# Will this change to a Trainium2 kernel pass its check?

The kernel runs 3 model parts in a row (granite350, mixerl, yuan) on the 8 cores of one Trainium2 chip. It is written with Tile and Bass and kept as a source tree under src/, which a build step joins into one file. The check builds it, runs it in the instruction-level simulator with the race detector on, and compares the outputs with a reference. The source before the change passes.

## The change

~~~diff
--- a/src/granite350/order.py
+++ b/src/granite350/order.py
@@ -29,7 +29,7 @@
     def first():
         mixer_fold.scale(S, nc, k)
         S.pool.wait(S.dve, S.dve.n)
-        blank(S, nc, k.y.y0, *k.y.y2)
+        blank(S, nc, k.y.y0)
     with k.beats.section("granite_early") as S:
         mlp.early(S, nc, k, (first, lambda: fold.scale(S, nc, k, 0)))
     ex.pair(g.got[mlp.rows(mlp.EARLY, True), :], g.part[mlp.rows(mlp.EARLY, False), :])
--- a/src/granite350/plan.py
+++ b/src/granite350/plan.py
@@ -30,8 +30,8 @@
         xs=[at(cell, f"xs{e}", [128, 8, 64]) for e, cell in enumerate(("xo", "part"))],
         xr=[ar.place(f"g_xr{e}", [128, 8, 64], BF, RECV + 28736 + 1024 * e) for e in range(2)],
         xT=[at("hT", "xT0", [128, 8, 128]), at("qT", "xT1", [128, 8, 128], at=2048)],
-        got=ar.place("g_got", [128, 1024], BF, RECV + 30784),
-        fr=ar.place("g_fr", [128, 1], F32, RECV + 32832),
+        got=ar.place("g_got", [128, 1024], BF, RECV),
+        fr=ar.place("g_fr", [128, 1], F32, RECV + 30784),
         fo=at("small2", "fo", [128, 1], F32, 448),
         sg=[at("p", f"sg{i}", [128, 512], F32, 2048 * i) for i in range(2)],
         hid=[at("mixN", f"hid{i}", [128, 512], at=1024 * i) for i in range(2)],
--- a/src/mixerl/channels.py
+++ b/src/mixerl/channels.py
@@ -3,7 +3,7 @@
 from src.common.types import ACT, BF, F32
 from src.mixerl import config as C
 from src.yuan import fold as yuan_fold
-NORM_BANKS = (4, 5, 0)
+NORM_BANKS = (4, 5, 4)
 def factors(S, nc, k):
     m, c = k.m, k.consts
     for j in range(C.TILES):
@@ -55,28 +55,26 @@
 def first(S, nc, k):
     m, c, ar = k.m, k.consts, k.arena
     k.hT_ready = {}
-    scaled = [yuan_fold.scale(S, nc, k, i) for i in (2, 3)]
+    scaled = yuan_fold.scale(S, nc, k, 3)
     factors(S, nc, k)
     norm(S, nc, k, C.FIRST)
+    S.dve.wait(S.act, scaled)
+    yuan_fold.add(S, nc, k, 3)
     up(S, nc, k, C.FIRST)
-    S.pe.wait(S.act, k.gelu_done[0])
-    norm(S, nc, k, C.LAST)
-    S.dve.wait(S.act, scaled[1])
-    for i in (2, 3):
-        yuan_fold.add(S, nc, k, i)
     for j in C.FIRST:
         down(S, nc, k, j)
     k.gelu_done = []
-    S.leave(S.pe, m.hT, c.ident, c.zeros, k.stream.tiles["m_up"], *ar.pairs[0:2], *m.hj)
+    S.leave(S.pe, m.hT, c.ident, c.zeros, k.stream.tiles["m_up"], *ar.pairs[0:2], *m.hj[0:2])
     S.leave(S.act, m.hT, m.gc, m.b_up, *ar.pairs[0:2])
-    S.leave(S.dve, m.x2full, m.hT, m.small, *ar.pairs[0:2], *m.hj)
+    S.leave(S.dve, m.x2full, m.hT, m.small, *ar.pairs[0:2], *m.hj[0:2])
     S.leave(S.pool, m.small, c.half)
 def last(S, nc, k):
-    m, ar = k.m, k.arena
-    k.hT_ready = {j: (S.act, 0) for j in C.LAST}
+    m, c, ar = k.m, k.consts, k.arena
+    norm(S, nc, k, C.LAST)
     up(S, nc, k, C.LAST)
     k.gelu_done = []
     nc.scalar.preload_act_table(ACT.Silu)
-    S.leave(S.pe, m.hT, m.gc, k.stream.tiles["m_up"], *ar.pairs[0:2])
+    S.leave(S.pe, m.hT, m.gc, c.ident, k.stream.tiles["m_up"], *ar.pairs[0:3], m.hj[2])
     S.leave(S.act, m.gc, m.b_up, *ar.pairs[0:2])
+    S.leave(S.dve, m.x2full, m.hT, m.small, m.hj[2], ar.pairs[2])
 
--- a/src/mixerl/order.py
+++ b/src/mixerl/order.py
@@ -24,6 +24,7 @@
     yuan_fold.section(k, 1, 2)
     with section("granite_late_down") as S:
         mlp.late_down(S, nc, k)
+    yuan_fold.section(k, 2, 3)
     ex.pair(g.got[mlp.rows(mlp.LATE, True), :], g.part[mlp.rows(mlp.LATE, False), :])
     warm.waiting(k, 6, 12)
     k.stream.batch("y_in6", sent=(m.x2b,))
@@ -32,15 +33,12 @@
     for j in C.FIRST:
         ex.scatter(m.got[j], m.part[j])
     k.stream.batch("y_in7", sent=m.part[0:2])
-    yuan_fold.section(k, 4, 6)
     with section("mixer_last") as S:
         channels.last(S, nc, k)
+    yuan_fold.section(k, 4, 5)
     warm.waiting(k, 7, 8)
-    with section("granite_late_output") as S:
-        mlp.output(S, nc, k, mlp.LATE)
-    for j in C.FIRST:
-        with section(f"mixer_output{j}") as S:
-            output.run(S, nc, k, j)
+    with section("mixer_output") as S:
+        output.first(S, nc, k)
     ex.gather_rows(m.y1[0], m.y1o[0])
     with section("yuan_pad") as S:
         yuan_hidden.pad_weights(S, nc, k)
@@ -48,6 +46,8 @@
     with section("mixer_down2") as S:
         channels.down(S, nc, k, 2)
     ex.scatter(m.got[2], m.part[2])
-    yuan_fold.section(k, 6, 8)
+    yuan_fold.section(k, 5, 8)
+    with section("granite_late_output") as S:
+        mlp.output(S, nc, k, mlp.LATE)
     warm.waiting(k, 7, 20)
 
--- a/src/mixerl/output.py
+++ b/src/mixerl/output.py
@@ -1,8 +1,18 @@
 from src.common import reduce
-def run(S, nc, k, j, bank=6):
+from src.common.types import ALU
+def first(S, nc, k, bank=6):
     m, c, ar = k.m, k.consts, k.arena
-    out = m.y1o[0][:, j, :] if j < 2 else m.y1o[1][:]
-    reduce.run(S, nc, c.ident, ar.bank(bank)[:, 0:128], [m.got[j][:, q, :] for q in range(8)], m.x2[:, j, :], out)
-    S.leave(S.pe, m.got[j], c.ident, ar.pairs[bank // 2])
-    S.leave(S.dve, m.x2, m.y1o[j // 2], ar.pairs[bank // 2])
+    out = ar.bank(bank)[:, 0:256]
+    for j in range(2):
+        for q in range(8):
+            last = nc.tensor.matmul(out[:, 128 * j : 128 * j + 128], lhsT=c.ident[:], rhs=m.got[j][:, q, :], start=j + q == 0, stop=j + q == 8)
+    S.dve.wait(S.pe, S.pe.mark(last))
+    S.dve.mark(nc.vector.tensor_tensor(m.y1o[0][:], out.rearrange("p (j f) -> p j f", j=2), m.x2[:, 0:2, :], op=ALU.add))
+    S.leave(S.pe, *m.got[0:2], c.ident, ar.pairs[bank // 2])
+    S.leave(S.dve, m.x2, m.y1o[0], ar.pairs[bank // 2])
+def last(S, nc, k, bank):
+    m, c, ar = k.m, k.consts, k.arena
+    reduce.run(S, nc, c.ident, ar.bank(bank)[:, 0:128], [m.got[2][:, q, :] for q in range(8)], m.x2[:, 2, :], m.y1o[1][:])
+    S.leave(S.pe, m.got[2], c.ident, ar.pairs[bank // 2])
+    S.leave(S.dve, m.x2, m.y1o[1], ar.pairs[bank // 2])
 
--- a/src/yuan/hidden.py
+++ b/src/yuan/hidden.py
@@ -1,5 +1,6 @@
 from src.common.matmul import accumulate
 from src.common.types import ACT, ALU
+from src.results import blank
 from src.yuan import config as C
 from src.yuan import norm
 RING = (0, 1, 3)
@@ -17,6 +18,7 @@
         marks.append(accumulate(S, nc, out, [(w[i][:, q, a : a + n], m.yT[:, i, :]) for i in range(8)]))
     pad_units(S, nc, k)
     S.dve.wait(S.pool, S.pool.n)
+    blank(S, nc, *m.y2)
     for b, q in ((0, 0), (0, 1), (1, 0)):
         product(b, q)
     norm.factors(S, nc, k)
--- a/src/yuan/order.py
+++ b/src/yuan/order.py
@@ -7,7 +7,7 @@
         norm.turn(S, nc, k)
         hidden.run(S, nc, k)
         S.pe.wait(S.dve, k.hid_done[3])
-        mixer_output.run(S, nc, k, 2, bank=0)
+        mixer_output.last(S, nc, k, bank=0)
         for h in range(2):
             hidden.down(S, nc, k, 0, h, first=True)
     ex.gather(y.y0[:], k.g.y0[:])
~~~

## Review

The diff moves g_got to RECV, changes NORM_BANKS, replaces the output reductions of tiles 0 and 1 by start=j+q==0 matmuls and reorders sections. Starting from the hunk in src/mixerl/order.py: in what order do the sections, exchanges, streams and warm-ups around the changed lines run before the change?

~~~text
$ cat -n src/mixerl/order.py | sed -n '1,60p'
1	from src.common import warm
2	from src.granite350 import mlp
3	from src.granite350.config import EARLY
4	from src.mixerl import channels, hand, output, tokens
5	from src.mixerl import config as C
6	from src.yuan import fold as yuan_fold
7	from src.yuan import hidden as yuan_hidden
8	def run(k):
9	    nc, g, m, ex, section = k.nc, k.g, k.m, k.ex, k.beats.section
10	    own = dict(rearrange="R (j i) (S f) -> S (i R) j f", sizes={"i": 16})
11	    with section("mixer_hand") as S:
12	        mlp.output(S, nc, k, mlp.EARLY)
13	        hand.run(S, nc, k)
14	    ex.send(m.ht[:], m.hn[0:EARLY, :], **own)
15	    ex.send(m.xt[:], g.y0[0:EARLY, :], **own)
16	    with section("granite_late_up") as S:
17	        mlp.late_up(S, nc, k)
18	        S.pool.mark(nc.gpsimd.tensor_copy(k.consts.ident32[:], k.consts.ident[:]))
19	        S.leave(S.pool, k.consts.ident, k.consts.ident32)
20	    k.stream.batch("m_down", sent=(m.hn, g.y0))
21	    with section("mixer_tokens") as S:
22	        tokens.run(S, nc, k)
23	    ex.gather_rows(m.x2full, m.x2b)
24	    yuan_fold.section(k, 1, 2)
25	    with section("granite_late_down") as S:
26	        mlp.late_down(S, nc, k)
27	    ex.pair(g.got[mlp.rows(mlp.LATE, True), :], g.part[mlp.rows(mlp.LATE, False), :])
28	    warm.waiting(k, 6, 12)
29	    k.stream.batch("y_in6", sent=(m.x2b,))
30	    with section("mixer_channels") as S:
31	        channels.first(S, nc, k)
32	    for j in C.FIRST:
33	        ex.scatter(m.got[j], m.part[j])
34	    k.stream.batch("y_in7", sent=m.part[0:2])
35	    yuan_fold.section(k, 4, 6)
36	    with section("mixer_last") as S:
37	        channels.last(S, nc, k)
38	    warm.waiting(k, 7, 8)
39	    with section("granite_late_output") as S:
40	        mlp.output(S, nc, k, mlp.LATE)
41	    for j in C.FIRST:
42	        with section(f"mixer_output{j}") as S:
43	            output.run(S, nc, k, j)
44	    ex.gather_rows(m.y1[0], m.y1o[0])
45	    with section("yuan_pad") as S:
46	        yuan_hidden.pad_weights(S, nc, k)
47	    k.stream.batch("y_down2", sent=m.y1o[0:1])
48	    with section("mixer_down2") as S:
49	        channels.down(S, nc, k, 2)
50	    ex.scatter(m.got[2], m.part[2])
51	    yuan_fold.section(k, 6, 8)
52	    warm.waiting(k, 7, 20)
~~~

The order is printed: granite_late_output at lines 39-40 precedes mixer_output0 and 1, and the diff puts it after the scatter into m.got[2] at line 50, so g.got must live longer. From the plan.py hunk, which moves g_got to RECV: which files in src/ place tiles at RECV offsets?

~~~text
$ grep -rnE 'RECV|NORM_BANKS|ar\.place\(|arena\.place\(|def section|def leave|def place' src
src/common/section.py:29:    def leave(self, line, *tensors):
src/common/section.py:36:    def section(self, name):
src/common/arena.py:3:RING, CONST, RECV, WORK = 0, 106496, 110592, 163328
src/common/arena.py:20:    def place(self, name, shape, dtype, offset):
src/common/arena.py:38:        t = self.arena.place(name, shape, dtype, self.at)
src/common/stream.py:23:    def place(self, n):
src/common/stream.py:26:            self.tiles[name] = self.arena.place(name, shape, BF, SLOT * slot)
src/setup.py:2:from src.common.arena import CONST, RECV, Arena, Region
src/setup.py:20:    region = Region(ar, CONST, RECV)
src/granite350/plan.py:2:from src.common.arena import RECV
src/granite350/plan.py:19:        kTp=ar.place("g_kTp", [128, 4, 6, 128], BF, RECV + 36928),
src/granite350/plan.py:31:        xr=[ar.place(f"g_xr{e}", [128, 8, 64], BF, RECV + 28736 + 1024 * e) for e in range(2)],
src/granite350/plan.py:33:        got=ar.place("g_got", [128, 1024], BF, RECV + 30784),
src/granite350/plan.py:34:        fr=ar.place("g_fr", [128, 1], F32, RECV + 32832),
src/granite350/plan.py:40:        kall=ar.place("g_kall", [128, 8, 256], BF, RECV),
src/granite350/plan.py:41:        vall=ar.place("g_vall", [128, 8, 256], BF, RECV + 4096),
src/build.py:181:    def place(name):
src/mixerl/plan.py:2:from src.common.arena import RECV
src/mixerl/plan.py:8:        return ar.place("m_" + name, shape, BF, RECV + at)
src/mixerl/channels.py:6:NORM_BANKS = (4, 5, 0)
src/mixerl/channels.py:23:        out = ar.bank(NORM_BANKS[j]).bitcast(BF)
src/yuan/plan.py:2:from src.common.arena import RECV
src/yuan/plan.py:9:        return ar.place("y_" + name, shape, BF, RECV + at)
src/yuan/fold.py:18:def section(k, a, b, scaled=False):
~~~

The grep lists three tenants of RECV: src/granite350/plan.py, src/mixerl/plan.py through line 8 and src/yuan/plan.py through line 9, but not the mixer offsets. Which mixer tiles and offsets share RECV to RECV+2048 with the new g_got, and where are x2full, hj and the y1 tiles?

~~~text
$ cat -n src/mixerl/plan.py | sed -n '1,50p'
1	from types import SimpleNamespace
2	from src.common.arena import RECV
3	from src.common.types import BF, F32
4	def tensors(ar):
5	    def at(cell, name, shape, dtype=BF, at=0, wide=False):
6	        return ar.cell(cell, "m_" + name, shape, dtype, at, wide)
7	    def recv(at, name, shape):
8	        return ar.place("m_" + name, shape, BF, RECV + at)
9	    return SimpleNamespace(
10	        hn=at("x", "hn", [128, 1024]),
11	        hj=[at("kT", f"hj{i}", [128, 1024], at=2048 * i) for i in range(3)],
12	        hT=at("qT", "hT", [128, 8, 384], wide=True),
13	        gc=at("vx", "gc", [128, 4, 384]),
14	        x2b=at("vx", "x2b", [128, 420], at=3072),
15	        part=[at("rope_b", "part0", [128, 8, 128]), at("rope_b", "part1", [128, 8, 128], at=2048), at("hT", "part2", [128, 8, 128])],
16	        gt=at("mixT", "gt", [128, 4, 128]),
17	        h=at("mixT", "h", [128, 3, 128], at=1024),
18	        x2=at("part", "x2", [128, 3, 128], F32),
19	        y1o=[at("kr", "y1o0", [128, 2, 128]), at("v", "y1o1", [128, 128])],
20	        small=at("small2", "small", [128, 64], F32),
21	        b_up=at("small2", "b_up", [128, 4], F32, 256),
22	        xt=recv(8192, "xt", [128, 3, 128]),
23	        ht=recv(8960, "ht", [128, 3, 128]),
24	        x2full=recv(9728, "x2full", [128, 8, 420]),
25	        got=[recv(16448 + 2048 * j, f"got{j}", [128, 8, 128]) for j in range(3)],
26	        y1=[recv(22592, "y1a", [128, 8, 2, 128]), recv(26688, "y1b", [128, 8, 128])],
27	    )
28	def loads(stream, w, *names):
29	    tok = [
30	        (w["w_tu0"].rearrange("(k p) n -> p k n", p=128), lambda t: t[:, 0:1536].rearrange("p (k n) -> p k n", k=3)),
31	        (w["w_td0"].rearrange("(k p) n -> p k n", p=128), lambda t: t[:, 1536:3072].rearrange("p (k n) -> p k n", k=4)),
32	    ]
33	    every = {
34	        "m_tok": ([128, 3072], tok),
35	        "m_up": ([128, 8, 512], [(w["w_c0up"].rearrange("(p k) n -> p k n", p=128), lambda t: t[:])]),
36	        "m_down": ([128, 4, 1024], [(w["w_c0down"].rearrange("(k p) n -> p k n", p=128), lambda t: t[:])]),
37	    }
38	    for name in names:
39	        stream.add(name, *every[name])
~~~

The grep pointed to line 9 of src/yuan/plan.py as the yuan placement at RECV, without offsets. Which yuan tiles share RECV to RECV+2048 with the new g_got, and where do y.y0, y.y2 and yT lie?

~~~text
$ cat -n src/yuan/plan.py | sed -n '1,60p'
1	from types import SimpleNamespace
2	from src.common.arena import RECV
3	from src.common.types import BF, F32
4	from src.yuan import config as C
5	def tensors(ar):
6	    def at(cell, name, shape, dtype=BF, at=0):
7	        return ar.cell(cell, "y_" + name, shape, dtype, at)
8	    def recv(at, name, shape):
9	        return ar.place("y_" + name, shape, BF, RECV + at)
10	    return SimpleNamespace(
11	        yT=at("rope_b", "yT", [128, 8, 256]),
12	        rt=at("qr", "rt", [128, 2, 128], F32),
13	        rb=at("qr", "rb", [128, 256], F32, 1024),
14	        junk=[at("xs", "junk0", [128, 1024]), at("xo", "junk1", [128, 1024])],
15	        hid=at("vx", "hid", [128, 6, 256]),
16	        tg=[at("mixT", f"tg{i}", [128, 256], F32, 1024 * i) for i in range(2)],
17	        tu=[at("mixN", f"tu{i}", [128, 256], F32, 1024 * i) for i in range(2)],
18	        sg=[at("x", f"sg{i}", [128, 256], F32, 1024 * i) for i in range(2)],
19	        part=[at("kT", f"part{i}", [128, 1024], at=2048 * i) for i in range(4)],
20	        out=[at("vx", f"out{i}", [128, 128], at=3072 + 256 * i) for i in range(4)],
21	        small=at("small", "small", [128, 8], F32),
22	        got=[recv(28736 + 2048 * i, f"got{i}", [128, 8, 128]) for i in range(4)],
23	        y0=recv(36928, "y0all", [128, 7, 1024]),
24	        y2=[recv(2048 * i, f"y2all{i}", [128, 7, 128]) for i in range(4)],
25	    )
26	def loads_in(stream, w, blocks):
27	    for i in blocks:
28	        parts = []
29	        for half in range(2):
30	            for q, name in enumerate(("w_gate", "w_up")):
31	                row = C.HALF * half + 128 * i
32	                parts.append((w[name][row : row + 128, :], lambda t, n=2 * half + q: t[:, n, :]))
33	        stream.add(f"y_in{i}", [128, 4, C.OWN], parts)
34	def loads_down(stream, w):
35	    for i in range(3):
36	        parts = []
37	        for q in range(2):
38	            a, n = C.HID[2 * i + q]
39	            parts.append((w["w_down"][a : a + n, :], lambda t, q=q, n=n: t[0:n, q, :]))
40	        stream.add(f"y_down{i}", [128, 2, C.DIM], parts, slot=(11, 12, 10)[i])
~~~

src/yuan/plan.py line 24 puts y2all0 at RECV, [128,7,128] BF, over the new g_got; the first grep showed g_kall at RECV too. Mixer RECV tiles start at 8192. From the order.py hunk: in what order do the send into g.kall, blank and the early pair into g.got run?

~~~text
$ cat -n src/granite350/order.py | sed -n '1,50p'
1	from src.granite350 import attention, front, mixout, mlp, query
2	from src.mixerl import fold as mixer_fold
3	from src.results import blank
4	from src.yuan import fold
5	def run(k):
6	    nc, g, c, ex = k.nc, k.g, k.consts, k.ex
7	    gains = [(eng, c.gains[i], k.sems[n], list(c.gain_loads(2 * i, 2 * i + 2))) for i, (eng, n) in enumerate(((nc.scalar, "gains"), (nc.sync, "late")))]
8	    rows = (nc.sync, c.raw, k.sems["rows"], list(c.row_loads()))
9	    own = [(nc.sync, tile, k.sems[n], [(tile[:], src[:].unsqueeze(0).broadcast_to((128, 128)))]) for n, (tile, src) in k.rows.items()]
10	    rows_to_all = dict(repeat="R (j i) f -> S (i R) j f", sizes={"i": 16})
11	    k.pid_sp = nc.sync.partition_id()
12	    x, cos, sin = (front.own_rows(k, n, t) for n, t in (("x", g.x), ("cos", k.cos), ("sin", k.sin)))
13	    k.stream.batch(gains[0], x, "w_k", cos, sin, "w_v")
14	    with k.beats.section("granite_consts") as S:
15	        front.constants(S, nc, k)
16	    k.attn = query.State()
17	    with k.beats.section("granite_front") as S:
18	        front.run(S, nc, k)
19	        query.run(S, nc, k)
20	    for out, src in ((g.kall, g.kr), (g.vall, g.v)):
21	        ex.send(out[:], src[:], **rows_to_all)
22	    k.stream.batch("w_o1", gains[1], rows, *own, "w_down1", sent=(g.kr, g.v))
23	    with k.beats.section("granite_own") as S:
24	        attention.run(S, nc, k)
25	        mixout.run(S, nc, k)
26	    for out, src in ((g.xr[0], g.xs[0]), (g.xr[1], g.xs[1]), (g.fr, g.fo)):
27	        ex.pair(out[:], src[:])
28	    k.stream.batch("y_in3", sent=(*g.xs, g.fo))
29	    def first():
30	        mixer_fold.scale(S, nc, k)
31	        S.pool.wait(S.dve, S.dve.n)
32	        blank(S, nc, k.y.y0, *k.y.y2)
33	    with k.beats.section("granite_early") as S:
34	        mlp.early(S, nc, k, (first, lambda: fold.scale(S, nc, k, 0)))
35	    ex.pair(g.got[mlp.rows(mlp.EARLY, True), :], g.part[mlp.rows(mlp.EARLY, False), :])
36	    with k.beats.section("granite_late_gate") as S:
37	        mlp.late_gate(S, nc, k)
38	    fold.section(k, 0, 1, scaled=True)
~~~

The grep gave def leave at line 29 and def section at line 36 of src/common/section.py, while the diff's S.leave lists change for pairs, hj and x2full. How does a section start and leave its tensors, and what do later uses of those tensors wait for?

~~~text
$ cat -n src/common/section.py | sed -n '1,60p'
1	class Line:
2	    def __init__(self, eng, sem):
3	        self.eng, self.sem, self.n, self.met = eng, sem, 0, {}
4	    def mark(self, inst):
5	        inst.then_inc(self.sem, 1)
6	        self.n += 1
7	        return self.n
8	    def settle(self, inst):
9	        self.wait(self, self.mark(inst))
10	        return self.n
11	    def wait(self, line, n):
12	        if n > self.met.get(line, 0):
13	            self.eng.wait_ge(line.sem, n)
14	            self.met[line] = n
15	class Section:
16	    def __init__(self, tc, sems, name):
17	        self.tc, self.name, self.done = tc, name, {}
18	        nc = tc.nc
19	        self.pe, self.act, self.dve, self.pool = (Line(e, s) for e, s in zip((nc.tensor, nc.scalar, nc.vector, nc.gpsimd), sems))
20	    def __enter__(self):
21	        self.body = self.tc.tile_critical(name=self.name, done=self.done)
22	        self.body.__enter__()
23	        return self
24	    def __exit__(self, *exc):
25	        for line in (self.pe, self.act, self.dve, self.pool):
26	            if line.n:
27	                self.done.setdefault((line.sem, line.n), [])
28	        return self.body.__exit__(*exc)
29	    def leave(self, line, *tensors):
30	        if line.n:
31	            self.done.setdefault((line.sem, line.n), []).extend(t[:] for t in tensors)
32	class Beats:
33	    def __init__(self, tc):
34	        self.tc, self.k = tc, 0
35	        self.sets = [[tc.alloc_semaphore(f"{e}{i}") for e in ("pe", "act", "dve", "pool")] for i in range(2)]
36	    def section(self, name):
37	        self.k += 1
38	        return Section(self.tc, self.sets[self.k % 2], name)
~~~

The diff of src/mixerl/order.py shows ex.pair filling g.got, ex.scatter filling m.got and ex.gather_rows filling m.y1[0], all through ex. How does src/common/exchange.py order a peer's incoming write against this core's earlier reads of the same bytes at RECV?

~~~text
$ cat -n src/common/exchange.py | sed -n '1,70p'
1	from concourse import mybir
2	from concourse.replica_groups import get_cc_xor_peer_info
3	from src.common.types import ALL, I32
4	class Exchange:
5	    def __init__(self, tc, stack, buffers, count):
6	        self.tc, self.k = tc, 0
7	        self.cc = stack.enter_context(tc.collective(replica_groups=ALL, shared_outs=[b[:] for b in buffers], sems=count))
8	    def send(self, out, src, **pattern):
9	        sem = self._next()
10	        inc = self.cc.remote_dma_broadcast_einops(out, src, remote_sem=sem, **pattern)
11	        self.cc.wait_inc(sem, inc, acquire=[out])
12	    def gather_rows(self, out, src):
13	        src = src[:].bitcast(I32)
14	        out, src = (_flat(t, n) for t, n in ((out[:].bitcast(I32), 2), (src, 1)))
15	        self.send(out, src, repeat="R p f -> S p R f")
16	    def scatter(self, out, src):
17	        self.send(out[:], _flat(src[:], 1), rearrange="R p (S f) -> S p R f")
18	    def pair(self, out, src):
19	        sem = self._next()
20	        out, src = (_flat(t, 1) for t in (out, src))
21	        for arm in self.tc.SwitchCoreId([mybir.EngineType.Pool], n=128):
22	            peer = get_cc_xor_peer_info(arm.logical % 128, 1)
23	            self.cc.remote_dma(out.bitcast(I32), src.bitcast(I32), remote_sem=sem, pid=peer.peer_pid, routing_id=peer.peer_routing_id, dma_engine_mask=peer.peer_dma_mask)
24	        self.cc.wait_inc(sem, bin(peer.peer_dma_mask).count("1"), acquire=[out])
25	    def gather(self, out, src):
26	        sem = self._next()
27	        for arm in self.tc.SwitchCoreId([mybir.EngineType.Pool], n=128):
28	            core = arm.logical % 128
29	            rank = core % 8
30	            if rank:
31	                peer = get_cc_xor_peer_info(core, rank)
32	                self.cc.remote_dma(out[:, rank - 1, :], src, remote_sem=sem, pid=peer.peer_pid, routing_id=peer.peer_routing_id, dma_engine_mask=peer.peer_dma_mask)
33	            else:
34	                masks = [get_cc_xor_peer_info(core + r, r).peer_dma_mask for r in range(1, 8)]
35	                self.cc.wait_inc(sem, sum(bin(m).count("1") for m in masks), acquire=[out])
36	    def _next(self):
37	        self.k += 1
38	        return self.cc.sems[self.k - 1]
39	def _flat(ap, dims):
40	    names = "abcd"[: len(ap.shape) - 1]
41	    kept, merged = names[: dims - 1], names[dims - 1 :]
42	    return ap.rearrange(f"p {' '.join(names)} -> p {' '.join(kept)} ({' '.join(merged)})") if len(merged) > 1 else ap
~~~

In exchange.py lines 25-35 the arm of rank 0 announces the arrivals with wait_inc, and section.py lines 29-31 bind tensors to a line's count. These lines show no signal by which a receiver tells a sender that its buffer is free. From the hunk of src/yuan/order.py: where are y2 gathered, relative to hidden.run, where the diff now blanks y2?

~~~text
$ cat -n src/yuan/order.py | sed -n '1,45p'
1	from src.mixerl import output as mixer_output
2	from src.yuan import config as C
3	from src.yuan import hidden, norm, output
4	def run(k):
5	    nc, m, y, ex, section = k.nc, k.m, k.y, k.ex, k.beats.section
6	    with section("yuan_hidden") as S:
7	        norm.turn(S, nc, k)
8	        hidden.run(S, nc, k)
9	        S.pe.wait(S.dve, k.hid_done[3])
10	        mixer_output.run(S, nc, k, 2, bank=0)
11	        for h in range(2):
12	            hidden.down(S, nc, k, 0, h, first=True)
13	    ex.gather(y.y0[:], k.g.y0[:])
14	    for i, (t, h) in enumerate(C.UNITS):
15	        if t:
16	            with section(f"yuan_down{h}") as S:
17	                hidden.down(S, nc, k, t, h)
18	        ex.scatter(y.got[i], y.part[i])
19	        if i == 1:
20	            ex.gather_rows(m.y1[1], m.y1o[1])
21	    for i in range(len(C.UNITS)):
22	        with section(f"yuan_output{i}") as S:
23	            output.run(S, nc, k, i)
24	        ex.gather(y.y2[i][:], y.out[i][:])
~~~

src/granite350/order.py and src/yuan/hidden.py of the diff both touch y2, and the granite_early section shows blank running after a wait on the vector engine. What does blank do, on which engine, and what does it leave, and which lines name g.got, y.y2 or g.fr?

~~~text
$ grep -rnE 'blank|memset|memzero|g\.got|\.y2\b|g\.fr\b|def output|def scale|def add|def waiting|def run\(S, nc, ident|leave\(S\.pool' src
src/common/warm.py:9:def waiting(k, bank, count):
src/common/reduce.py:2:def run(S, nc, ident, bank, parts, residual, out):
src/common/stream.py:9:    def add(self, name, shape, parts, slot=None):
src/common/consts.py:32:        p.settle(g.memset(self.ident[:], 0.0))
src/common/consts.py:34:        p.settle(g.memset(self.half[:], -0.5))
src/common/consts.py:39:        p.settle(g.memset(edge, 0.0))
src/results.py:2:def blank(S, nc, *tiles):
src/results.py:4:        S.pool.mark(nc.gpsimd.memset(t[:], 0.0))
src/results.py:5:        S.leave(S.pool, t)
src/results.py:17:        start(out=dst[:, 128:1024], in_=y.y2[i][:].rearrange("p c f -> p (c f)"))
src/setup.py:43:    buffers = [g.kall, g.vall, *g.xr, g.fr, g.got, m.xt, m.ht, m.x2full, *m.got, *m.y1, *y.got, y.y0, *y.y2]
src/granite350/query.py:28:    S.leave(S.pool, m.small)
src/granite350/mlp.py:11:    small, fr = k.g.small, k.g.fr
src/granite350/mlp.py:103:def output(S, nc, k, e):
src/granite350/order.py:3:from src.results import blank
src/granite350/order.py:26:    for out, src in ((g.xr[0], g.xs[0]), (g.xr[1], g.xs[1]), (g.fr, g.fo)):
src/granite350/order.py:32:        blank(S, nc, k.y.y0, *k.y.y2)
src/granite350/order.py:35:    ex.pair(g.got[mlp.rows(mlp.EARLY, True), :], g.part[mlp.rows(mlp.EARLY, False), :])
src/granite350/front.py:13:    zeros = S.dve.mark(nc.vector.memset(c.zeros[:], 0.0))
src/granite350/front.py:19:    nc.vector.memset(m.vx[:, :, :, 64:65], 1.0)
src/granite350/front.py:20:    nc.vector.memset(m.kT[64:96, 0], 1.0)
src/granite350/front.py:21:    nc.vector.memset(m.kTp[64:96, 0], 1.0)
src/granite350/front.py:22:    nc.vector.memset(m.qT[64:96], 0.0)
src/granite350/front.py:69:    S.leave(S.pool, c.half, c.edge, c.ahead)
src/granite350/mixout.py:64:    S.leave(S.pool, m.small, c.half)
src/granite350/attention.py:30:    S.leave(S.pool, m.kT, m.kTp, m.qr, m.rope_a, m.rope_b)
src/granite350/keys.py:23:    S.leave(S.pool, m.vx, m.vall)
src/mixerl/hand.py:10:    S.leave(S.pool, m.small, c.half)
src/mixerl/order.py:19:        S.leave(S.pool, k.consts.ident, k.consts.ident32)
src/mixerl/order.py:27:    ex.pair(g.got[mlp.rows(mlp.LATE, True), :], g.part[mlp.rows(mlp.LATE, False), :])
src/mixerl/channels.py:73:    S.leave(S.pool, m.small, c.half)
src/mixerl/fold.py:15:def scale(S, nc, k):
src/yuan/norm.py:34:    S.leave(S.pool, m.small, c.half)
src/yuan/order.py:24:        ex.gather(y.y2[i][:], y.out[i][:])
src/yuan/fold.py:9:def scale(S, nc, k, i):
src/yuan/fold.py:14:def add(S, nc, k, i):
src/yuan/hidden.py:64:    S.leave(S.pool, w)
src/yuan/hidden.py:67:    S.leave(S.pool, k.y.hid)
src/yuan/hidden.py:71:        S.pool.settle(nc.gpsimd.memset(rows[a:b], 0.0))
~~~

The NORM_BANKS hunk puts tiles 0 and 2 both in bank 4, and the next hunk of channels.py changes the leave lists around pairs[2] and hj. What do norm, up and down read and write in src/mixerl/channels.py, in which banks, and which of them leave pairs[2]?

~~~text
$ cat -n src/mixerl/channels.py | sed -n '1,80p'
1	from src.common import norms, transpose, warm
2	from src.common.matmul import accumulate
3	from src.common.types import ACT, BF, F32
4	from src.mixerl import config as C
5	from src.yuan import fold as yuan_fold
6	NORM_BANKS = (4, 5, 0)
7	def factors(S, nc, k):
8	    m, c = k.m, k.consts
9	    for j in range(C.TILES):
10	        last = nc.vector.bn_aggr(m.small[:, 16 * j : 16 * j + 2], m.x2full[:, :, 384 + 12 * j : 396 + 12 * j].bitcast(F32))
11	    came = S.dve.mark(last)
12	    S.pe.wait(S.dve, came)
13	    warm.keep(S, nc, k, 7, 12)
14	    S.pool.wait(S.dve, came)
15	    var = m.small[:, 0 : 16 * C.TILES].rearrange("p (j s) -> p j s", s=16)[:, :, 1]
16	    S.dve.wait(S.pool, norms.rsqrt(S, nc, var, var, 1.0, C.EPS, c.half[:].broadcast_to((128, C.TILES))))
17	def norm(S, nc, k, tiles):
18	    m, c, ar = k.m, k.consts, k.arena
19	    for j in tiles:
20	        src = m.x2full[:, :, 128 * j : 128 * j + 128]
21	        h = S.dve.mark(norms.apply(nc, m.hj[j][:].rearrange("p (c f) -> p c f", c=8), src, m.small[:, 16 * j : 16 * j + 2]))
22	        S.pe.wait(S.dve, h)
23	        out = ar.bank(NORM_BANKS[j]).bitcast(BF)
24	        cols = m.hj[j][:].rearrange("p (q i) -> p i q", i=8)
25	        t = transpose.blocks(S, nc, c.ident, [out[:, 128 * i : 128 * i + 128] for i in range(8)], [cols[:, i, :] for i in range(8)])
26	        line, copy = ((S.act, nc.scalar.copy), (S.dve, nc.vector.tensor_copy))[j > 0]
27	        line.wait(S.pe, t)
28	        k.hT_ready[j] = (line, line.mark(copy(m.hT[:, :, 128 * j : 128 * j + 128], out.rearrange("p (i t) -> p i t", i=8))))
29	def up(S, nc, k, group):
30	    m, ar = k.m, k.arena
31	    w = k.stream.tiles["m_up"]
32	    for j in group:
33	        S.pe.wait(*k.hT_ready[j])
34	    cols = slice(128 * group[0], 128 * group[-1] + 128)
35	    k.gelu_done = []
36	    for n in range(4):
37	        out = ar.bank(n)[:, 0 : 128 * len(group)]
38	        t = accumulate(S, nc, out, [(w[:, i, 128 * n : 128 * n + 128], m.hT[:, i, cols]) for i in range(8)])
39	        S.act.wait(S.pe, t)
40	        k.gelu_done.append(S.act.mark(nc.scalar.activation(m.gc[:, n, cols], out, ACT.Gelu_apprx_tanh, bias=m.b_up[:, n : n + 1])))
41	def down(S, nc, k, j):
42	    m, ar = k.m, k.arena
43	    w = k.stream.tiles["m_down"]
44	    for mark in k.gelu_done:
45	        S.pe.wait(S.act, mark)
46	    for n in range(2):
47	        out = ar.bank(4 + 2 * (j % 2) + n)
48	        t = accumulate(S, nc, out, [(m.gc[:, q, 128 * j : 128 * j + 128], w[:, q, 512 * n : 512 * n + 512]) for q in range(4)])
49	        line, copy = ((S.act, nc.scalar.copy), (S.dve, nc.vector.tensor_copy))[n]
50	        line.wait(S.pe, t)
51	        line.mark(copy(m.part[j][:, 4 * n : 4 * n + 4, :], out.rearrange("p (c f) -> p c f", c=4)))
52	    S.leave(S.pe, m.gc, w, ar.pairs[2 + j % 2])
53	    S.leave(S.act, m.part[j], ar.pairs[2 + j % 2])
54	    S.leave(S.dve, m.part[j], ar.pairs[2 + j % 2])
55	def first(S, nc, k):
56	    m, c, ar = k.m, k.consts, k.arena
57	    k.hT_ready = {}
58	    scaled = [yuan_fold.scale(S, nc, k, i) for i in (2, 3)]
59	    factors(S, nc, k)
60	    norm(S, nc, k, C.FIRST)
61	    up(S, nc, k, C.FIRST)
62	    S.pe.wait(S.act, k.gelu_done[0])
63	    norm(S, nc, k, C.LAST)
64	    S.dve.wait(S.act, scaled[1])
65	    for i in (2, 3):
66	        yuan_fold.add(S, nc, k, i)
67	    for j in C.FIRST:
68	        down(S, nc, k, j)
69	    k.gelu_done = []
70	    S.leave(S.pe, m.hT, c.ident, c.zeros, k.stream.tiles["m_up"], *ar.pairs[0:2], *m.hj)
71	    S.leave(S.act, m.hT, m.gc, m.b_up, *ar.pairs[0:2])
72	    S.leave(S.dve, m.x2full, m.hT, m.small, *ar.pairs[0:2], *m.hj)
73	    S.leave(S.pool, m.small, c.half)
74	def last(S, nc, k):
75	    m, ar = k.m, k.arena
76	    k.hT_ready = {j: (S.act, 0) for j in C.LAST}
77	    up(S, nc, k, C.LAST)
78	    k.gelu_done = []
79	    nc.scalar.preload_act_table(ACT.Silu)
80	    S.leave(S.pe, m.hT, m.gc, k.stream.tiles["m_up"], *ar.pairs[0:2])
~~~

yuan/order.py lines 18 and 24 send part[i] before y2[i], so a peer's y2[i] likely needs this core's part[i]; results.py line 4 marks each memset on pool. From the hidden.py hunk: after the moved blank, does the vector engine wait for a later pool count before hid and part[0], and what do lines 60-71 leave?

~~~text
$ cat -n src/yuan/hidden.py | sed -n '1,72p'
1	from src.common.matmul import accumulate
2	from src.common.types import ACT, ALU
3	from src.yuan import config as C
4	from src.yuan import norm
5	RING = (0, 1, 3)
6	def run(S, nc, k):
7	    m, ar = k.y, k.arena
8	    k.hid_done, marks = [], []
9	    w = [k.stream.tiles[f"y_in{i}"] for i in range(8)]
10	    for mark in k.yT_ready:
11	        S.pe.wait(*mark)
12	    def product(b, q):
13	        a, n = C.HID[b]
14	        if b >= 3:
15	            S.pe.wait(S.dve, k.hid_done[b - 3])
16	        out = ar.bank(2 * RING[b % 3] + q)[0:n, 0:256]
17	        marks.append(accumulate(S, nc, out, [(w[i][:, q, a : a + n], m.yT[:, i, :]) for i in range(8)]))
18	    pad_units(S, nc, k)
19	    S.dve.wait(S.pool, S.pool.n)
20	    for b, q in ((0, 0), (0, 1), (1, 0)):
21	        product(b, q)
22	    norm.factors(S, nc, k)
23	    product(1, 1)
24	    for q in range(2):
25	        product(2, q)
26	    S.dve.wait(S.act, k.rb_ready)
27	    for b, (a, n) in enumerate(C.HID):
28	        gate, up = (ar.bank(2 * RING[b % 3] + q)[0:n, 0:256] for q in range(2))
29	        tg, tu, sg = (x[b % 2][0:n, :] for x in (m.tg, m.tu, m.sg))
30	        S.dve.wait(S.pe, marks[2 * b])
31	        S.act.wait(S.dve, S.dve.mark(nc.vector.tensor_tensor(tg, gate, m.rb[0:n, :], op=ALU.mult)))
32	        s = S.act.mark(nc.scalar.activation(sg, tg, ACT.Silu))
33	        S.dve.wait(S.pe, marks[2 * b + 1])
34	        S.dve.settle(nc.vector.tensor_tensor(tu, up, m.rb[0:n, :], op=ALU.mult))
35	        S.dve.wait(S.act, s)
36	        k.hid_done.append(S.dve.mark(nc.vector.tensor_tensor(m.hid[0:n, b, :], tu, sg, op=ALU.mult)))
37	        if b + 3 < len(C.HID):
38	            for q in range(2):
39	                product(b + 3, q)
40	    pairs = [ar.pairs[i] for i in RING]
41	    S.leave(S.pe, m.yT, *w, *pairs)
42	    S.leave(S.act, *m.sg, *m.tg)
43	    S.leave(S.dve, m.rb, m.hid, *m.tg, *m.tu, *m.sg, *pairs)
44	def down(S, nc, k, t, h, first=False):
45	    m, ar = k.y, k.arena
46	    last = len(C.HID) - 1
47	    for n, q in enumerate((2 * h, 2 * h + 1)):
48	        bank = ar.bank(4 * (1 - t) + q)
49	        for b in range(last + 1):
50	            w = k.stream.tiles[f"y_down{b // 2}"]
51	            if first:
52	                S.pe.wait(S.dve, k.hid_done[b])
53	            inst = nc.tensor.matmul(bank, lhsT=m.hid[:, b, 128 * t : 128 * t + 128], rhs=w[:, b % 2, 512 * q : 512 * q + 512], start=b == 0, stop=b == last)
54	        line, copy = ((S.act, nc.scalar.copy), (S.dve, nc.vector.tensor_copy))[n]
55	        line.wait(S.pe, S.pe.mark(inst))
56	        line.mark(copy(m.part[2 * t + h][:, 512 * n : 512 * n + 512], bank))
57	    pair = ar.pairs[2 * (1 - t) + h]
58	    S.leave(S.pe, m.hid, *[k.stream.tiles[f"y_down{i}"] for i in range(3)], pair)
59	    S.leave(S.act, m.part[2 * t + h], pair)
60	    S.leave(S.dve, m.part[2 * t + h], pair)
61	def pad_weights(S, nc, k):
62	    w = k.stream.place(len(k.stream.plan) - 1)
63	    _zeros(S, nc, w[:, 1, :])
64	    S.leave(S.pool, w)
65	def pad_units(S, nc, k):
66	    _zeros(S, nc, k.y.hid[:, 5, :])
67	    S.leave(S.pool, k.y.hid)
68	def _zeros(S, nc, rows):
69	    S.pool.wait(S.pool, S.pool.n)
70	    for a, b in ((32, 64), (64, 128)):
71	        S.pool.settle(nc.gpsimd.memset(rows[a:b], 0.0))
~~~

hidden.py lines 22-36 place norm.factors after the moved blank and line 26 waits for rb_ready, but do not show its pool wait. From those lines and the output.py hunk: where do rsqrt and rb_ready stand, does any passing matmul start one bank once for several column ranges, and which granite tiles share cells kr and hT?

~~~text
$ grep -rnE 'start=|"(kr|hT)"|rsqrt\(|rb_ready|def (factors|turn)|reduce\.run' src
src/common/warm.py:3:        nc.tensor.matmul(k.arena.bank(bank)[:, 0:256], lhsT=k.consts.ident[:], rhs=k.consts.zeros[:], start=True, stop=True)
src/common/warm.py:7:    S.pe.mark(nc.tensor.matmul(k.arena.bank(bank)[:, 0:128], lhsT=c.ident[:], rhs=c.ident[:], start=True, stop=True))
src/common/reduce.py:5:        last = nc.tensor.matmul(bank, lhsT=ident[:], rhs=part, start=i == 0, stop=i == n - 1)
src/common/consts.py:20:    def turned(self, src):
src/common/consts.py:42:    def turn_rows(self, S, nc, bank):
src/common/matmul.py:4:        inst = nc.tensor.matmul(out, lhsT=lhsT, rhs=rhs, start=first and i == 0, stop=last and i == n - 1)
src/common/norms.py:7:def rsqrt(S, nc, out, in_, scale, eps, half):
src/common/norms.py:21:    S.dve.wait(S.pool, rsqrt(S, nc, stats[:, 13:14], stats[:, 13:14], 1.0, eps, half))
src/granite350/query.py:43:def turn(S, nc, k, kv, bank, ready):
src/granite350/probs.py:27:        last = nc.tensor.matmul(bank[:, at : at + 128], lhsT=m.kT[:, kv, b, :], rhs=queries[:, 0:128], start=True, stop=True)
src/granite350/probs.py:29:            last = nc.tensor.matmul(bank[:, at + 128 : at + 128 * n], lhsT=m.kTp[:, kv, b, :], rhs=queries[:, 128:], start=True, stop=True)
src/granite350/probs.py:46:            last = nc.tensor.matmul(out[:, t, :], lhsT=m.p[q % 4][:, a : a + 128], rhs=m.vx[:, b, kv, :], start=first, stop=end)
src/granite350/mlp.py:10:def factors(S, nc, k):
src/granite350/front.py:38:    r1 = norms.rsqrt(S, nc, k.r1, k.ss1, 1 / C.DIM, C.EPS, c.half[:])
src/granite350/mixout.py:19:            last = nc.tensor.matmul(ar.bank(4 + n), lhsT=m.mixT[:, kp, g, :], rhs=wo[:, g, 512 * n : 512 * n + 512], start=kp + g == 0, stop=kp == 1 and g == 3)
src/granite350/mixout.py:51:    r2 = norms.rsqrt(S, nc, k.r2, k.ss2, 1 / C.DIM, C.EPS, c.half[:])
src/granite350/plan.py:11:        hT=at("hT", "hT", [128, 8, 128]),
src/granite350/plan.py:14:        kr=at("kr", "kr", [128, 256]),
src/granite350/plan.py:32:        xT=[at("hT", "xT0", [128, 8, 128]), at("qT", "xT1", [128, 8, 128], at=2048)],
src/granite350/attention.py:34:def turn(S, nc, k):
src/granite350/scores.py:14:        nc.tensor.matmul(pair[:, a:b], lhsT=lhsT, rhs=keys[:, a:b], start=True, stop=True)
src/granite350/scores.py:16:    S.dve.wait(S.pe, S.pe.mark(nc.tensor.matmul(pair[:, n - 256 : n], lhsT=lhsT, rhs=own, start=True, stop=True)))
src/granite350/scores.py:26:        last = nc.tensor.matmul(out[:, 128 * t : 128 * t + 128], lhsT=m.mrow[:, u : u + 1], rhs=c.ident[:], start=True, stop=True)
src/granite350/keys.py:3:def turn(S, nc, k, kp, bank):
src/mixerl/tokens.py:14:            last = nc.tensor.matmul(out, lhsT=up[:, i, 128 * n : 128 * n + 128], rhs=m.h[:, i, :], start=i == 0, stop=i == 2)
src/mixerl/tokens.py:20:            last = nc.tensor.matmul(places[j], lhsT=down[:, i, 128 * j : 128 * j + 128], rhs=m.gt[:, i, :], start=i == 0 and j < 2, stop=i == 3 and j != 1)
src/mixerl/output.py:5:    reduce.run(S, nc, c.ident, ar.bank(bank)[:, 0:128], [m.got[j][:, q, :] for q in range(8)], m.x2[:, j, :], out)
src/mixerl/plan.py:12:        hT=at("qT", "hT", [128, 8, 384], wide=True),
src/mixerl/plan.py:15:        part=[at("rope_b", "part0", [128, 8, 128]), at("rope_b", "part1", [128, 8, 128], at=2048), at("hT", "part2", [128, 8, 128])],
src/mixerl/plan.py:19:        y1o=[at("kr", "y1o0", [128, 2, 128]), at("v", "y1o1", [128, 128])],
src/mixerl/channels.py:7:def factors(S, nc, k):
src/mixerl/channels.py:16:    S.dve.wait(S.pool, norms.rsqrt(S, nc, var, var, 1.0, C.EPS, c.half[:].broadcast_to((128, C.TILES))))
src/mixerl/fold.py:8:            last = nc.tensor.matmul(out[:, n : n + 1], lhsT=w[:, i, 128 * n : 128 * n + 128], rhs=k.b_c16[:, i : i + 1], start=i == 0, stop=i == 7)
src/yuan/norm.py:4:def turn(S, nc, k):
src/yuan/norm.py:19:    k.r_ready = norms.rsqrt(S, nc, m.small[:, 2:4], m.small[:, 0:2], 1 / C.HALF, C.EPS, c.half[:].broadcast_to((128, 2)))
src/yuan/norm.py:20:def factors(S, nc, k):
src/yuan/norm.py:30:    k.rb_ready = S.act.mark(nc.scalar.copy(m.rb[:], out))
src/yuan/output.py:6:    reduce.run(S, nc, c.ident, ar.bank(6 + i % 2)[:, 0:128], [m.got[i][:, q, :] for q in range(8)], own[:, C.UNITS[i][0], :], m.out[i][:])
src/yuan/hidden.py:26:    S.dve.wait(S.act, k.rb_ready)
src/yuan/hidden.py:53:            inst = nc.tensor.matmul(bank, lhsT=m.hid[:, b, 128 * t : 128 * t + 128], rhs=w[:, b % 2, 512 * q : 512 * q + 512], start=b == 0, stop=b == last)
~~~

norm.py line 19 puts rsqrt in turn, ahead of the moved blank; line 30 sets rb_ready on act. tokens.py line 20 also omits start for j of 2. The other granite tiles listed in kr and hT are kr, hT and xT0. Pool work inside norm.factors (lines 20-34) was not read and stays open. Does the run report a race on y2?

## Verdict

1. The change moves the memsets of y2 from granite_early to yuan_hidden, puts g_got at RECV, delays granite_late_output and merges two mixer reductions.
2. g_got (2048 bytes at RECV) shares bytes with g_kall and y2all0; the mixer RECV tiles begin at RECV+8192. The late output precedes yuan_hidden, but its reads and Tile's ordering of overlapping tiles were not read: open, likely ordered.
3. Bank 4 in channels.py: in first, the act copy of tile 0 precedes the GELUs that down awaits (lines 44-45). In last, pairs[2] is now left by PE and DVE. Likely safe.
4. Merged reduction: one start and one stop for two column ranges; tokens.py line 20 likely uses the same form. The start semantics were not read: open.
5. y2 weighs most. Peers write y2[i] by ex.gather (yuan/order.py line 24), and exchange.py lines 25-35 give no receiver-ready handshake. A peer's y2[0] likely needs only this core's part[0], which hidden.py lines 59-60 tie to act and dve marks. Formerly blank ran many sections earlier. Now blank follows S.dve.wait(S.pool, S.pool.n), so that wait misses its four pool marks; rsqrt sits earlier, in norm.turn (norm.py line 19). No line read makes part[0] wait for the memsets. Pool issue order likely does not count, since the code settles pool on itself (hidden.py lines 69-71).
6. Likely result: a peer's y2 write races with the memset. Open: pool work in norm.factors and waits that Tile adds.

Forecast: data race.

## The check

~~~text
tile_stack_granite350_mixerl_yuan.py: 42 modules, 1433 lines
E   concourse.bass_interp.WorkerRaceCondition: Worker process crashed during simulation: 1 (exit code 1)
E   Worker 1 raised bass_rust.RaceCondition: Multi-core race on timed_kernel/y_y2all0_186: prior op issued by core 0, current op issued by core 3 (detected on core 0)
E   WRITE(timed_kernel/y_y2all0_186) without proper synchronization with prior op WRITE(timed_kernel/y_y2all0_186) which is core 0 Pool instruction #37, but this WRITE is only synchronized with core 0 Pool instructions through #36.
E   Prior Instruction I-2430 :  PL Memset wait:S[pool0]>=14 out=[dt.bfloat16@timed_kernel/y_y2all0_186_set:[[896, 128], [1, 896]]] mode=Const constant=0  update:S[pool0]++1 layer=timed_kernel
E   Current Instruction I-2862 :  PL RemoteDMAHostgenTriggerAnt wait:S[monotonic_255]>=R[Pool_monotonic_255_cnt] out=[dt.bfloat16@timed_kernel/y_y2all0_186_set+256:[[896, 128], [1, 128]]] in=[dt.bfloat16@timed_kernel/y_out0_176_set:[[128, 128], [1, 128]]] local_sem_update=SyncUpdate(sync_type='semaphore', id=161, ant_name='DMAHOSTGEN1_88', update_mode='sem-add-imm', update_value=16, update_reg=None) dma_engine_masks=[65535] alu_ops=[0] n_srcs=[1] n_dsts=[1] dst_core_ids=[4] dst_routing_ids=[0] dst_write_sems=[154] dst_write_sem_names=['collective_20_88'] src_core_ids=[256] src_read_sems=[256] src_read_sem_names=['']  layer=timed_kernel
E   Prior WRITE AP: PhysicalAccessPattern(ap=[[896, 128], [1, 896]], offset=0, dtype=dt.bfloat16, dynamic_ap_info=None, memref='timed_kernel/y_y2all0_186', memsetref='timed_kernel/y_y2all0_186_set', shape_register=None, bass_ap=None)
E   Current WRITE AP: PhysicalAccessPattern(ap=[[896, 128], [1, 128]], offset=256, dtype=dt.bfloat16, dynamic_ap_info=None, memref='timed_kernel/y_y2all0_186', memsetref='timed_kernel/y_y2all0_186_set', shape_register=None, bass_ap=None)
E   Shadow view of prior WRITE:1162
E   Shadow view of current WRITE:191
E   Prior Instruction Traceback:
E     File "test_sim_stack_granite350_mixerl_yuan.py", line 1161, in test_tile_stack_granite350_mixerl_yuan
E       _rtest()
E     File "test_sim_stack_granite350_mixerl_yuan.py", line 867, in test_tile_stack_granite350_mixerl_yuan
E       _ret = tile_stack_granite350_mixerl_yuan_kernel(tc, ins, outs)
E     File "src/main.py:11, in tile_stack_granite350_mixerl_yuan_kernel
E       schedule__run(tc, ins, outs)
E     File "src/schedule.py:11, in schedule__run
E       yuan_order__run(k)
E     File "src/yuan/order.py:8, in yuan_order__run
E       yuan_hidden__run(S, nc, k)
E     File "src/yuan/hidden.py:21, in yuan_hidden__run
E       results__blank(S, nc, *m.y2)
E     File "src/results.py:4, in results__blank
E       S.pool.mark(nc.gpsimd.memset(t[:], 0.0))
E   Current Instruction Traceback:
E     File "test_sim_stack_granite350_mixerl_yuan.py", line 1161, in test_tile_stack_granite350_mixerl_yuan
E       _rtest()
E     File "test_sim_stack_granite350_mixerl_yuan.py", line 867, in test_tile_stack_granite350_mixerl_yuan
E       _ret = tile_stack_granite350_mixerl_yuan_kernel(tc, ins, outs)
E     File "src/main.py:11, in tile_stack_granite350_mixerl_yuan_kernel
E       schedule__run(tc, ins, outs)
E     File "src/schedule.py:11, in schedule__run
E       yuan_order__run(k)
E     File "src/yuan/order.py:24, in yuan_order__run
E       ex.gather(y.y2[i][:], y.out[i][:])
E     File "src/common/exchange.py:32, in gather
E       self.cc.remote_dma(out[:, rank - 1, :], src, remote_sem=sem, pid=peer.peer_pid, routing_id=peer.peer_routing_id, dma_engine_mask=peer.peer_dma_mask)
E     File "concourse/tile.py", line 1128, in remote_dma
1 failed
~~~

## Finding the cause

The run does report a race on y2: core 3's gather write at src/yuan/order.py line 24 against core 0's memset at hidden.py line 21, with Pool synchronized only through instruction 36 and the memset being 37. From norm.factors, left open before: do lines 1-40 of src/yuan/norm.py put any pool wait or mark after the blank?

~~~text
$ cat -n src/yuan/norm.py | sed -n '1,40p'
1	from src.common import norms, transpose
2	from src.common.types import ALU, BF
3	from src.yuan import config as C
4	def turn(S, nc, k):
5	    m, c, ar = k.y, k.consts, k.arena
6	    y1 = k.m.y1[0]
7	    k.yT_ready = []
8	    for h in range(2):
9	        bank = ar.bank(4 + h).bitcast(BF)
10	        outs = [bank[:, 256 * i + 128 * t : 256 * i + 128 * t + 128] for i in range(4) for t in range(2)]
11	        srcs = [y1[:, i, t, :] for i in range(4 * h, 4 * h + 4) for t in range(2)]
12	        p = transpose.blocks(S, nc, c.ident, outs, srcs)
13	        line, copy = ((S.act, nc.scalar.copy), (S.dve, nc.vector.tensor_copy))[h]
14	        line.wait(S.pe, p)
15	        k.yT_ready.append((line, line.mark(copy(m.yT[:, 4 * h : 4 * h + 4, :].rearrange("p i t -> p (i t)"), bank))))
16	    rows = [(m.junk[t][:].rearrange("p (c f) -> p c f", c=8), y1[:, :, t, :], m.small[:, t : t + 1]) for t in range(2)]
17	    S.pool.wait(S.act, norms.square_sum(S, nc, *rows[0]))
18	    S.pool.wait(S.dve, S.dve.mark(nc.vector.tensor_tensor_reduce(rows[1][0], rows[1][1], rows[1][1], 1.0, 0.0, ALU.mult, ALU.add, rows[1][2])))
19	    k.r_ready = norms.rsqrt(S, nc, m.small[:, 2:4], m.small[:, 0:2], 1 / C.HALF, C.EPS, c.half[:].broadcast_to((128, 2)))
20	def factors(S, nc, k):
21	    m, c, ar = k.y, k.consts, k.arena
22	    S.dve.wait(S.pool, k.r_ready)
23	    for t in range(2):
24	        d = nc.vector.tensor_copy(m.rt[:, t, :], m.small[:, 2 + t : 3 + t].broadcast_to((128, 128)))
25	    S.pe.wait(S.dve, S.dve.mark(d))
26	    out = ar.bank(5)[:, 0:256]
27	    for t in range(2):
28	        p = nc.tensor.transpose(out[:, 128 * t : 128 * t + 128], m.rt[:, t, :], c.ident32[:])
29	    S.act.wait(S.pe, S.pe.mark(p))
30	    k.rb_ready = S.act.mark(nc.scalar.copy(m.rb[:], out))
31	    S.leave(S.pe, k.m.y1[0], m.rt, c.ident, c.ident32, ar.pairs[2])
32	    S.leave(S.act, k.m.y1[0], m.yT, m.junk[0], m.small, m.rb, ar.pairs[2])
33	    S.leave(S.dve, k.m.y1[0], m.junk[1], m.yT, m.rt, m.small, ar.pairs[2])
34	    S.leave(S.pool, m.small, c.half)
~~~

norm.py shows no pool instruction in factors: line 22 waits for r_ready, which line 19 sets in turn before the blank, so factors does not wait for the memsets. Still unread is the use of g.got, which shares y2all0's bytes: which engines read g.got in mlp.output, from line 103, and do they leave it?

~~~text
$ cat -n src/granite350/mlp.py | sed -n '85,125p'
85	    S.leave(S.act, m.part, m.hidT, m.small, *ar.pairs)
86	def late_gate(S, nc, k):
87	    gate(S, nc, k, LATE, products(S, nc, k, LATE, "w_gate"))
88	def late_up(S, nc, k):
89	    m, ar = k.g, k.arena
90	    hid = up(S, nc, k, LATE, products(S, nc, k, LATE, "w_up"), (0, 0))
91	    for n in range(2):
92	        flip(S, nc, k, LATE, n, hid[n], S.act, nc.scalar.copy)
93	    S.leave(S.pe, *m.hid, k.consts.ident, ar.pairs[2])
94	    S.leave(S.dve, *m.hid, *m.sg, m.small, ar.pairs[1])
95	    S.leave(S.act, m.hidT, ar.pairs[2])
96	def late_down(S, nc, k):
97	    m, ar = k.g, k.arena
98	    for n in range(2):
99	        evacuate(S, nc, k, LATE, n, down(S, nc, k, LATE, n))
100	    S.leave(S.pe, m.hidT, *[k.stream.tiles[f"w_down{h}"] for h in range(2)], ar.pairs[3])
101	    S.leave(S.act, m.part, ar.pairs[3])
102	    S.leave(S.dve, m.x1, ar.pairs[3])
103	def output(S, nc, k, e):
104	    m, own = k.g, rows(e, True)
105	    k.y0_ready = []
106	    for n, (line, eng) in enumerate(((S.dve, nc.vector), (S.pool, nc.gpsimd))):
107	        half = slice(512 * n, 512 * n + 512)
108	        k.y0_ready.append((line, line.settle(eng.tensor_tensor(m.y0[own, half], m.got[own, half], m.x1[own, half], op=ALU.add))))
109	        S.leave(line, m.y0, m.got, m.x1)
~~~

The race message's memset wrote y2all0 from line 4 of src/results.py, for each tile of y2 in turn. For the patch, which would put the blank before the vector engine's pool wait: does blank mark each memset, so that S.pool.n afterwards covers the last one?

~~~text
$ cat -n src/results.py | sed -n '1,22p'
1	from src.yuan.config import UNITS
2	def blank(S, nc, *tiles):
3	    for t in tiles:
4	        S.pool.mark(nc.gpsimd.memset(t[:], 0.0))
5	        S.leave(S.pool, t)
6	def store(k, outs):
7	    g, m, y, start = k.g, k.m, k.y, k.nc.sync.dma_start
8	    for j in range(2):
9	        start(out=_rows(outs[1], j), in_=m.y1[0][:, :, j, :])
10	    for c in range(8):
11	        rows = outs[0].rearrange("(p c) d -> c p d", c=8)[c]
12	        start(out=rows, in_=y.y0[:, c - 1, :] if c else g.y0[:])
13	    start(out=_rows(outs[1], 2), in_=m.y1[1][:])
14	    for i, (t, h) in enumerate(UNITS):
15	        dst = outs[2][128 * t : 128 * t + 128, 1024 * h : 1024 * h + 1024]
16	        start(out=dst[:, 0:128], in_=y.out[i][:])
17	        start(out=dst[:, 128:1024], in_=y.y2[i][:].rearrange("p c f -> p (c f)"))
18	def _rows(out, j):
19	    return out[128 * j : 128 * j + 128, :].rearrange("p (c f) -> p c f", c=8)
~~~

results.py line 4 does mark each memset, so S.pool.n taken after blank covers all tiles of its list. mlp.py lines 106-109 read g.got on dve and pool, settle, and leave it on both. Exchanging hidden.py lines 20 and 21 would put the four memsets under the dve wait. Does the changed kernel with that order run without a race and match the reference?

The race detector names core 3's remote write to y2all0 (src/yuan/order.py line 24) against core 0's Pool memset of y2all0 (hidden.py line 21, results.py line 4). The change moved this blank from granite_early into hidden.run and placed it after S.dve.wait(S.pool, S.pool.n). That wait therefore covers norm.turn and pad_units but not the memsets; the one Pool count that norm.factors awaits is the earlier r_ready (norm.py lines 19 and 22). Core 0's part[0], which a peer's y2[0] reduction needs, follows act and dve marks through hid_done. It can thus leave, and the peer can answer, with the memset unordered: the detector sees Pool through instruction 36, and the memset is 37. Blanking before the wait puts the memsets ahead of hid_done and part.

~~~diff
--- a/src/yuan/hidden.py
+++ b/src/yuan/hidden.py
@@ -17,8 +17,8 @@
         out = ar.bank(2 * RING[b % 3] + q)[0:n, 0:256]
         marks.append(accumulate(S, nc, out, [(w[i][:, q, a : a + n], m.yT[:, i, :]) for i in range(8)]))
     pad_units(S, nc, k)
+    blank(S, nc, *m.y2)
     S.dve.wait(S.pool, S.pool.n)
-    blank(S, nc, *m.y2)
     for b, q in ((0, 0), (0, 1), (1, 0)):
         product(b, q)
     norm.factors(S, nc, k)
~~~

The y2 race likely disappears, because the vector engine waits for all four memsets before it marks hid_done, which part and every peer's answer follow. The check then likely passes. The merged reduction's single start and the late output at its new place remain the less certain points.

~~~text
tile_stack_granite350_mixerl_yuan.py: 42 modules, 1433 lines
Relative error of output 0 in the simulator: 1.542e-03
Relative error of output 1 in the simulator: 3.785e-03
Relative error of output 2 in the simulator: 4.892e-03
1 passed
~~~

The fix was run again with one part left out at a time (lines of the changed kernel):
- src/yuan/hidden.py:20: needed; without it: E   concourse.bass_interp.WorkerFailure: Worker process crashed during simulation: 2 (exit code 1), 3 (exit code 1), 4 (exit code 1), 5 (exit code 1), 6 (exit code 1), 7 (exit code 1), 8 (exit code 1)
- src/yuan/hidden.py:21: needed; without it: E   concourse.bass_interp.WorkerRaceCondition: Worker process crashed during simulation: 1 (exit code 1), 2 (exit code 1), 3 (exit code 1), 4 (exit code 1), 5 (exit code 1), 6 (exit code 1), 7 (exit c

## Why

In the changed src/yuan/hidden.py, S.dve.wait(S.pool, S.pool.n) takes its count before blank marks the memsets of y2, and the one Pool count that norm.factors awaits is r_ready, set earlier in norm.turn. So hid_done, and through it part[0], could go ahead without them. The run reported a RaceCondition: core 3's gather write to y2all0 was synchronized with core 0's Pool only through instruction 36, and the memset was 37. With the two lines exchanged and nothing else altered, the check passed. The rerun at line 21 kept the old blank behind the wait besides the new one; it raced too, but its tensor is not printed. To carry away: with the memsets of y2 only after that wait in hidden.run, a peer's write raced; with them only before it, the check passed.

Read before the verdict: src/mixerl/order.py:1-60, src/mixerl/plan.py:1-50, src/yuan/plan.py:1-60, src/granite350/order.py:1-50, src/common/section.py:1-60, src/common/exchange.py:1-70, src/yuan/order.py:1-45, src/mixerl/channels.py:1-80, src/yuan/hidden.py:1-72.
